# Will this change to a Trainium2 kernel pass its check?

The kernel runs 4 model parts in a row (eva02, gmlpl, whispd, pythia410) on the 8 cores of one Trainium2 chip. It is written with Tile and Bass and kept as a source tree under src/, which a build step joins into one file. The check builds it, runs it in the instruction-level simulator with the race detector on, and compares the outputs with a reference. The source before the change passes.

## The change

~~~diff
--- a/src/common/norm.py
+++ b/src/common/norm.py
@@ -33,7 +33,7 @@
     wait(nc.vector, t)
     t = buf.aggregated = s.dve(nc.vector.bn_aggr(out=buf.mv[:], in_=buf.st[:]))
     t = power(env, s, buf.mv[:, 1:2], eps, buf.power[:buf.rows, :], t, busy)
-    s.keep(t, buf.st, buf.power)
+    s.keep(t, buf.st, buf.mv, buf.power)
     return t
 def row_apply(env, s, buf, out, src, ready, free=None):
     nc = env.nc
--- a/src/common/own.py
+++ b/src/common/own.py
@@ -1,23 +1,21 @@
 from src.common.section import wait
-from src.common.warm import warm
 def pick(k, n, b, a=16):
     wide, at = k.picks[a]
     return wide[:, at - a * b:at - a * b + a * n]
-def sum_rows(env, s, k, ps, land, rows, n, a, bias=None, residual=None, free=None, warmers=0):
-    nc = env.nc
-    halves, width = ps.shape[1], ps.shape[2]
-    if not isinstance(residual, list):
-        residual = [(k.ident[:rows, :rows], residual)] if residual is not None else []
-    wait(nc.tensor, free)
-    seeds = [(k.ones[:, :rows], bias)] * (bias is not None) + residual
-    for h in range(halves):
+def seed_rows(env, s, ps, seeds, free=None):
+    wait(env.nc.tensor, free)
+    for h in range(ps.shape[1]):
         for i, (lhs, rhs) in enumerate(seeds):
-            nc.tensor.matmul(ps[:, h, :], lhsT=lhs, rhs=rhs[:, h * width:(h + 1) * width], start=i == 0, stop=False)
-    warm(env, s, k, warmers)
+            mm = env.nc.tensor.matmul(ps[:, h, :], lhsT=lhs, rhs=rhs[:, h * ps.shape[2]:(h + 1) * ps.shape[2]], start=i == 0, stop=False)
+    return s.pe(mm)
+def add_rows(env, s, k, ps, land, n, a, fresh=False):
     ticks = []
-    for h in range(halves):
+    for h in range(ps.shape[1]):
         for b in range(n):
-            mm = nc.tensor.matmul(ps[:, h, :], lhsT=pick(k, n, b, a), rhs=land[:, b, h * width:(h + 1) * width], start=not seeds and b == 0, stop=b == n - 1)
+            mm = env.nc.tensor.matmul(ps[:, h, :], lhsT=pick(k, n, b, a), rhs=land[:, b, h * ps.shape[2]:(h + 1) * ps.shape[2]], start=fresh and b == 0, stop=b == n - 1)
         ticks.append(s.pe(mm))
     return ticks
+def sum_rows(env, s, k, ps, land, n, a, seeds):
+    seed_rows(env, s, ps, seeds)
+    return add_rows(env, s, k, ps, land, n, a)
 
--- a/src/common/rows.py
+++ b/src/common/rows.py
@@ -1,7 +1,7 @@
 from concourse.mybir import AluOpType as Alu
 from concourse.mybir import ActivationFunctionType as Act
 from src.common.section import wait
-def turn_slots(env, s, k, rows, dst, banks, cols, gain, bias, on_act, follow, lag=2, free=None):
+def turn_slots(env, s, k, rows, dst, banks, cols, gain, bias, on_act, follow, lag=2, extra=None, free=None):
     nc, n, kts = env.nc, rows.shape[1], dst.shape[1]
     ready = []
     for kt in range(kts):
@@ -10,6 +10,8 @@
         for b in range(n):
             tr = nc.tensor.transpose(ps[:, b * 128:(b + 1) * 128], rows[:, b, kt * 128:(kt + 1) * 128], k.ident[:])
         t = s.pe(tr)
+        if kt == lag and extra:
+            extra()
         if kt >= lag:
             follow(kt - lag, ready[kt - lag])
         g, o = cols(gain, kt), cols(bias, kt)
--- a/src/eva02/own.py
+++ b/src/eva02/own.py
@@ -1,7 +1,7 @@
 from concourse.mybir import AluOpType as Alu
 from src.common.arena import BF16
 from src.common.norm import row_apply, row_stats
-from src.common.own import sum_rows
+from src.common.own import add_rows, seed_rows, sum_rows
 from src.common.section import wait
 from src.common.warm import warm
 from src.eva02 import config as c
@@ -9,7 +9,7 @@
     return x[:].bitcast(BF16)[:, 1::2]
 def sum_attention(env, s, p, k, w, pair):
     ps = env.arena.pair(pair, 512, w.own)
-    ticks = sum_rows(env, s, k, ps, w.land, w.own, w.n, 16, bias=p.brow[0][:], residual=w.xo)
+    ticks = sum_rows(env, s, k, ps, w.land, w.n, 16, [(k.ones[:, :w.own], p.brow[0]), (k.ident[:w.own, :w.own], w.xo)])
     s.keep(ticks[-1], w.land, w.xo, p.brow[0], k.picks[16][0], k.ident, k.ones)
     warm(env, s, k, 6 if w.name == "a" else 0)
     return ticks
@@ -26,13 +26,17 @@
 def low(env, s, w):
     t = s.pool(env.nc.gpsimd.tensor_tensor(out=w.xo[:], in0=w.x1[:], in1=high(w.x1), op=Alu.subtract))
     s.keep(t, w.x1, w.xo)
-def sum_ffn(env, s, p, k, w, pair, whole):
-    ps, eye = env.arena.pair(pair, 512, w.own), k.ident[:w.own, :w.own]
-    residual = [(eye, high(w.x1)), (eye, w.xo)] if whole else []
-    ticks = sum_rows(env, s, k, ps, w.land, w.own, w.n, 16, bias=p.brow[1][:], residual=residual, warmers=3 * whole)
-    s.keep(ticks[-1], w.land, p.brow[1], k.picks[16][0], k.ones)
+def seed_ffn(env, s, p, k, w, pair, whole):
+    eye = k.ident[:w.own, :w.own]
+    seeds = [(k.ones[:, :w.own], p.brow[1])] + [(eye, high(w.x1)), (eye, w.xo)] * whole
+    t = seed_rows(env, s, env.arena.pair(pair, 512, w.own), seeds)
+    s.keep(t, p.brow[1], k.ones, env.arena.pairs[pair])
     if whole:
-        s.keep(ticks[-1], w.x1, w.xo, k.ident)
+        s.keep(t, w.x1, w.xo, k.ident)
+def sum_ffn(env, s, k, w, pair):
+    ps = env.arena.pair(pair, 512, w.own)
+    ticks = add_rows(env, s, k, ps, w.land, w.n, 16)
+    s.keep(ticks[-1], w.land, k.picks[16][0])
     return ps, ticks
 def add_residual(env, s, w, ps, ticks, pair):
     for h in range(2):
--- a/src/eva02/steps.py
+++ b/src/eva02/steps.py
@@ -70,12 +70,12 @@
 def low(env, p, wave):
     with Section(env, f"eva_low_{wave}") as s:
         own.low(env, s, p.w[wave])
-def gate_slots(env, s, k, p, w, slots, pair_of=(0, 1, 0), beside=None):
+def gate_slots(env, s, k, p, w, slots, pair_of=(0, 1, 0), extra=None, beside=None):
     pairs = env.arena.pairs
     g = ffn.Gate(env, s, p, k, w, {i: pair_of[i] for i in slots})
     ready = None
     if 0 in slots:
-        ready = turn_slots(env, s, k, w.rows, w.ht, (4, 5, 6), p.cols2, "g_m", "b_m", (1, 3, 5), g.block)
+        ready = turn_slots(env, s, k, w.rows, w.ht, (4, 5, 6), p.cols2, "g_m", "b_m", (1, 3, 5), g.block, extra=extra)
         s.keep(ready[-3:], pairs[2], pairs[3])
         s.keep(ready, p.cols2.cols)
     else:
@@ -90,11 +90,12 @@
     if w.n - 1 in slots:
         t = shared_stats.turn_out(env, s, k, w.hst, w.st_rows, 6, st, ready)
         s.keep(t, pairs[3])
-def gate(env, k, p, wave, slots=None, idle=0):
-    w = p.w[wave]
+def gate(env, k, p, wave, slots):
     with Section(env, f"eva_gate_{wave}") as s:
-        warm(env, s, k, idle)
-        gate_slots(env, s, k, p, w, range(w.n) if slots is None else slots)
+        gate_slots(env, s, k, p, p.w[wave], slots)
+def gate_and_seeds(env, k, p, pair):
+    with Section(env, "eva_gate_b") as s:
+        gate_slots(env, s, k, p, p.w["b"], [0], extra=lambda: own.seed_ffn(env, s, p, k, p.w["a"], pair, True))
 def gate_last(env, last):
     with Section(env, "eva_gate_last") as s:
         last.start(s)
@@ -130,18 +131,20 @@
         done, mv = shared_stats.collect(env, s, k, w.st_all, w.mv, w.n, 6, c.EPS)
         s.keep(done, env.arena.pairs[3])
         s.keep(mv, w.mv)
+        warm(env, s, k, 4)
 def finish(env, k, p, wave, pair, norm, idle=0):
     w = p.w[wave]
     with Section(env, f"eva_out_{wave}") as s:
         warm(env, s, k, idle)
-        whole = wave == "a"
-        ps, ticks = own.sum_ffn(env, s, p, k, w, pair, whole)
-        if whole:
+        if wave == "a":
+            ps, ticks = own.sum_ffn(env, s, k, w, pair)
             done = own.copy_out(env, s, w, ps, norm.stats(s, ps, ticks, env.arena.pairs[pair]), pair)
+            norm.apply(s, w.out, done)
         else:
+            own.seed_ffn(env, s, p, k, w, pair, False)
+            ps, ticks = own.sum_ffn(env, s, k, w, pair)
             done = own.add_residual(env, s, w, ps, ticks, pair)
             norm.stats(s, w.out[:].rearrange("p (h n) -> p h n", h=2), [done, None], w.out)
-        norm.apply(s, w.out, done)
 def store(env, w):
     for i in w.slots:
         t = c.ORDER[i]
--- a/src/gmlpl/enter.py
+++ b/src/gmlpl/enter.py
@@ -5,10 +5,11 @@
         self.env, self.w = env, w
     def stats(self, s, sums, ticks, home):
         sums = [(sums[:c.OWN, 0, :], ticks[0]), (sums[:c.OWN, 1, :c.D - 512], ticks[1])]
-        self.ready = row_stats(self.env, s, self.w.ln, sums, c.EPS)
+        self.section, self.ready = s, row_stats(self.env, s, self.w.ln, sums, c.EPS)
         s.keep(self.w.ln.read, home)
         return self.w.ln.read
     def apply(self, s, x, ready):
-        done = row_apply(self.env, s, self.w.ln, self.w.xn[:], x[:c.OWN, :c.D], [self.ready, ready])
+        ready = [self.ready, ready] if s is self.section else None
+        done = row_apply(self.env, s, self.w.ln, self.w.xn[:], x[:c.OWN, :c.D], ready)
         s.keep(done, self.w.xn, x)
 
--- a/src/gmlpl/output.py
+++ b/src/gmlpl/output.py
@@ -19,10 +19,10 @@
     s.keep([x, y], a.pairs[pair])
     s.keep(t, w.u, p.wout)
     return [x, y]
-def own_rows(env, s, p, k, w, x, pair, free=None):
+def own_rows(env, s, p, k, w, x, pair):
     nc = env.nc
     ps = env.arena.pair(pair, 384, c.OWN)
-    ticks = sum_rows(env, s, k, ps, w.land, c.OWN, w.n, 16, bias=p.bout[:], residual=x, free=free)
+    ticks = sum_rows(env, s, k, ps, w.land, w.n, 16, [(k.ones[:, :c.OWN], p.bout), (k.ident[:c.OWN, :c.OWN], x)])
     s.keep(ticks[-1], w.land, p.bout, k.picks[16][0], k.ident, k.ones)
     wait(nc.vector, ticks[0])
     a = s.dve(nc.vector.tensor_copy(w.out[:, 0:384], ps[:, 0, :]))
--- a/src/gmlpl/spatial.py
+++ b/src/gmlpl/spatial.py
@@ -39,8 +39,9 @@
     wait(nc.tensor, free)
     mixed = []
     for m in range(c.CK):
+        nc.tensor.matmul(a.bank(banks[m], t1 - t0), lhsT=k.ones[:], rhs=p.bpos[:, t0:t1], start=True, stop=False)
+    for m in range(c.CK):
         ps = a.bank(banks[m], t1 - t0)
-        nc.tensor.matmul(ps, lhsT=k.ones[:], rhs=p.bpos[:, t0:t1], start=True, stop=False)
         for j in range(last + 1):
             lo = max(t0, j * 128)
             wait(nc.tensor, ready[j - w.tiles[0]] if j >= w.tiles[0] and m == 0 else None)
--- a/src/gmlpl/steps.py
+++ b/src/gmlpl/steps.py
@@ -40,9 +40,11 @@
     with Section(env, "gmlp_mix_a") as s:
         ps_done, mv = shared_stats.collect(env, s, k, w.st_all, w.mv, w.n, 6, c.EPS)
         s.keep(ps_done, pairs[3])
-        wait(env.nc.tensor, between(s))
+        done = between(s)
+        warm(env, s, k, 3)
+        wait(env.nc.tensor, done)
         env.fill.put(s, 3, (7, 3, 2))
-        warm(env, s, k, 3)
+        warm(env, s, k, 1)
         normed = spatial.norm_gate(env, s, p, w, mv)
         mixed = spatial.mix(env, s, p, k, w, (4, 5, 6), normed, ps_done)
         s.keep(mixed, pairs[2], pairs[3], w.u)
--- a/src/pythia410/output.py
+++ b/src/pythia410/output.py
@@ -39,8 +39,8 @@
 def finish(env, s, p, k, pair):
     nc = env.nc
     ps = env.arena.pair(pair, 512, c.OWN)
-    residual = [(k.ones[:, :c.OWN], p.brow[1]), (k.own[c.OWN][:], p.x)]
-    ticks = sum_rows(env, s, k, ps, p.land, c.OWN, 1, c.OWN, bias=p.brow[0][:], residual=residual)
+    ones = k.ones[:, :c.OWN]
+    ticks = sum_rows(env, s, k, ps, p.land, 1, c.OWN, [(ones, p.brow[0]), (ones, p.brow[1]), (k.own[c.OWN][:], p.x)])
     wait(nc.vector, ticks[0])
     a = s.dve(nc.vector.tensor_copy(p.yown[:, 0:512], ps[:, 0, :]))
     wait(nc.scalar, ticks[1])
--- a/src/schedule.py
+++ b/src/schedule.py
@@ -72,9 +72,9 @@
         eva.down(env, k, e, "a", idle=4)
         m.scatter(ea.part[:], a=16)
     wload.output_weights(env, w, stream, "co", after=ea.hidt)
-    eva.gate(env, k, e, "b", [0])
+    eva.gate_and_seeds(env, k, e, 1)
     with meet(env, "a", ga.rows[:], env.y0[0:2]) as m:
-        eva.finish(env, k, e, "a", 2, OwnNorm(env, ga))
+        eva.finish(env, k, e, "a", 1, OwnNorm(env, ga))
         m.gather(ga.xn[:], SPREAD, a=16)
         m.gather(ea.out[:], TO_DRAM, a=16)
     last = LastSlot(env, e, k, eb, 0)
@@ -94,26 +94,29 @@
     gmlp.project_main(env, k, g, "a")
     eva.collect_hidden(env, k, e, "b")
     EvaPieces(env, e, k, eb).down(env.fill)
-    with meet(env, "a", w.land[:, 0, :], ga.land[:], w.xb[:], eb.land[:], env.y1[0:2], w.mg[:], gb.rows[:]) as m:
+    with meet(env, "a", w.land[:, 0, :], ga.land[:], w.xb[:], env.y1[0:2], eb.land[:], w.mg[:]) as m:
         gmlp.mix(env, k, g, lambda s: normalize(env, s, eb, None))
         m.scatter(g.part3[:], whisp.TO_OWNERS, a=wc.OWN)
         gmlp.partials(env, k, g)
         m.scatter(ga.part[:], a=16)
         whisp.enter_rows(env, k, w, g.bout, 1)
         m.gather(w.y1[:], whisp.TO_ALL)
-        eva.pieces(env, len(env.fill.left), (7, 5))
-        m.scatter(eb.part[:], a=16)
+        eva.pieces(env, 3, (7, 5))
         gmlp.finish(env, k, g, "a", ea.out, 1)
         m.gather(ga.out[:], TO_DRAM, a=16)
         pload.keys(env, q, stream, pcache.CHUNKS, after=w.xb)
+        whisp.self_norm(env, k, w)
+        m.scatter(eb.part[:], a=16)
         pload.values(env, q, stream, 1)
         pload.down(env, q, stream, 1)
         whisp.self_attend(env, k, w)
         m.gather(w.mix[:], STATS)
-        eva.finish(env, k, e, "b", 2, OwnNorm(env, gb))
+    enter = Enter(env, g, k, gb)
+    with meet(env, "a", gb.rows[:], w.pays[:]) as m:
+        norm = OwnNorm(env, gb)
+        eva.finish(env, k, e, "b", 2, norm)
+        whisp.cross_enter(env, k, w, lambda s: norm.apply(s, eb.out, None))
         m.gather(gb.xn[:], SPREAD, a=16)
-    enter = Enter(env, g, k, gb)
-    with meet(env, "a", w.pays[:]) as m:
         whisp.cross_attend(env, k, w)
         m.scatter(w.pay[:], "R (S a) n -> S a R n", a=wc.OWN)
     pload.attention_weights(env, q, stream, after=w.mixt)
@@ -130,6 +133,7 @@
     with meet(env, "a", w.land[:, 0, :], w.y[:]) as m:
         whisp.feed_forward(env, k, w)
         m.scatter(w.pd[:], whisp.TO_OWNERS, a=wc.OWN)
+        whisp.seed_finish(env, k, w)
         gmlp.norm_gate(env, k, g, "b")
         pythia.turn_keys(env, k, q, pcache.CHUNKS[3:], (4, 5), (0, 1, 2))
         whisp.finish(env, k, w)
--- a/src/whispd/block.py
+++ b/src/whispd/block.py
@@ -28,7 +28,7 @@
     t = row_stats(env, s, buf, [(ps[:, h, :], ticks[h]) for h in range(2)], c.EPS)
     wait(env.nc.scalar, buf.read)
     high = s.act(env.nc.scalar.copy(halves(hi[:]), ps))
-    return row_apply(env, s, buf, halves(xn[:]), ps, [t, high])
+    return row_apply(env, s, buf, xn[:], hi[:], [t, high])
 def low_part(env, s, ps, hi, lo):
     low = s.dve(env.nc.vector.tensor_tensor(out=halves(lo[:]), in0=ps, in1=halves(hi[:]), op=Alu.subtract))
     s.keep(low, hi, lo)
--- a/src/whispd/enter.py
+++ b/src/whispd/enter.py
@@ -6,10 +6,10 @@
     nc = env.nc
     rows = env.y0[0:2].rearrange("s (r two) d -> (s r) two d", two=2)
     nc.sync.dma_start(out=p.x0[:], in_=rows[bass.ds(env.rank_on(nc.sync) * c.OWN, c.OWN), 1, 0:c.D])
-def own_rows(env, s, p, k, bias, pair, free=None):
+def own_rows(env, s, p, k, bias, pair):
     nc = env.nc
     ps = env.arena.pair(pair, 384, c.OWN)
-    ticks = sum_rows(env, s, k, ps, p.land, c.OWN, 1, c.OWN, bias=bias[:], residual=p.x0, free=free)
+    ticks = sum_rows(env, s, k, ps, p.land, 1, c.OWN, [(k.ones[:, :c.OWN], bias), (k.ident[:c.OWN, :c.OWN], p.x0)])
     s.keep(ticks[-1], p.land, p.x0, bias, k.picks[c.OWN][0], k.ident, k.ones)
     wait(nc.vector, ticks[0])
     a = s.dve(nc.vector.tensor_copy(p.y1[:, 0:384], ps[:, 0, :]))
--- a/src/whispd/steps.py
+++ b/src/whispd/steps.py
@@ -1,6 +1,6 @@
 from concourse.mybir import ActivationFunctionType as Act
 from src.common.norm import row_norm
-from src.common.own import sum_rows
+from src.common.own import add_rows, seed_rows
 from src.common.section import Section, wait
 from src.common.warm import prime, warm
 from src.whispd import config as c
@@ -12,27 +12,35 @@
     with Section(env, "whisp_enter") as s:
         warm(env, s, k, idle)
         enter.own_rows(env, s, p, k, bias, pair)
-def self_attend(env, k, p, idle=0):
+def self_norm(env, k, p):
+    with Section(env, "whisp_norm") as s:
+        t = row_norm(env, s, [p.ln[0]], [(p.xb[:], p.xn[:], None)], c.EPS)
+        s.keep(t, p.xb, p.xn)
+        env.fill.put(s, len(env.fill.left), (7, 5))
+        warm(env, s, k, 2)
+def self_attend(env, k, p):
     with Section(env, "whisp_self") as s:
-        warm(env, s, k, 10)
-        t = row_norm(env, s, [p.ln[0]], [(p.xb[:], p.xn[:], None)], c.EPS)
-        s.keep(t, p.xb)
-        ready = turn(env, s, p, k, p.xn, p.ht, (4, 6), "g_a", "b_a", t)
+        ready = turn(env, s, p, k, p.xn, p.ht, (4, 6), "g_a", "b_a", None)
         warm(env, s, k, 3)
         s.keep(ready, p.xn)
         prime(env, s, k, Act.Exp)
         got = self_attention.project(env, s, p, k, ready)
         self_attention.attend(env, s, p, k, *got)
+def cross_enter(env, k, p, beside):
+    with Section(env, "whisp_cross_in") as s:
+        ps = env.arena.pair(0, 384, c.T)
+        seed(env, k, ps, c.T, p.brow[0], [(k.ident[:c.T, :c.T], p.xb)])
+        s.keep(self_attention.turn_mix(env, s, p, k, 5), p.mixt)
+        s.keep(s.now("pe"), p.brow[0], p.xb, k.ones, env.arena.pairs[0])
+        beside(s)
 def cross_attend(env, k, p):
     a = env.arena
     with Section(env, "whisp_cross") as s:
         ps = a.pair(0, 384, c.T)
-        seed(env, k, ps, c.T, p.brow[0], [(k.ident[:c.T, :c.T], p.xb)])
-        u = self_attention.turn_mix(env, s, p, k, 5)
-        ticks = back(env, s, ps, p.mixt, p.wo, u)
-        s.keep(ticks[-1], p.mixt, p.wo, p.brow[0], p.xb, k.ones)
+        ticks = back(env, s, ps, p.mixt, p.wo, None)
+        s.keep(ticks[-1], p.mixt, p.wo)
         t = norm_sum(env, s, p.ln[1], ps, ticks, p.hi, p.xn)
-        env.fill.put(s, 1) or warm(env, s, k, 6)
+        warm(env, s, k, 6)
         ready = turn(env, s, p, k, p.xn, p.ht, (4, 6), "g_c", "b_c", t)
         low = low_part(env, s, ps, p.hi, p.lo)
         s.keep(ready, p.xn)
@@ -44,22 +52,21 @@
     a = env.arena
     with Section(env, "whisp_join") as s:
         prime(env, s, k, Act.Exp)
-        env.fill.put(s, 1)
+        env.fill.put(s, 2, (7, 6))
         ps = a.pair(0, 384, c.OWN)
         mine = k.own[c.OWN][:]
         seed(env, k, ps, c.OWN, p.brow[1], [(mine, p.hi), (mine, p.lo)])
         def beside():
             prime(env, s, k, Act.Gelu_apprx_tanh)
-            env.fill.put(s, 2, (7, 6))
+            env.fill.put(s, 1)
         t = cross_attention.join(env, s, p, beside)
         u = cross_attention.turn_mix(env, s, p, k, 4, t)
-        st = other.stats(s)
         ticks = back(env, s, ps, p.cmixt, p.wco, u)
         s.keep(ticks[-1], p.cmixt, p.wco, p.brow[1], p.hi, p.lo, k.own[c.OWN], k.ones)
         t = norm_sum(env, s, p.ln[2], ps, ticks, p.oh, p.xn2)
-        other.out(s, 5, st)
-        env.fill.put(s, len(env.fill.left), (7, 6))
+        env.fill.put(s, len(env.fill.left), (6, 7))
         low = low_part(env, s, ps, p.oh, p.ol)
+        other.out(s, 5, other.stats(s))
         s.keep(t, p.xn2)
         s.keep(low, a.pairs[0])
 def feed_forward(env, k, p, idle=0):
@@ -72,14 +79,17 @@
         warm(env, s, k, 1)
         ffn.down_partial(env, s, p, 2, hid, ready)
         s.keep(hid, env.arena.pairs[0], env.arena.pairs[1])
-def finish(env, k, p, idle=0):
+def seed_finish(env, k, p):
+    with Section(env, "whisp_seed") as s:
+        eye = k.ident[:c.OWN, :c.OWN]
+        t = seed_rows(env, s, env.arena.pair(0, 384, c.OWN), [(k.ones[:, :c.OWN], p.brow[2]), (eye, p.oh), (eye, p.ol)])
+        s.keep(t, p.oh, p.ol, p.brow[2], k.ident, k.ones, env.arena.pairs[0])
+def finish(env, k, p):
     nc, a = env.nc, env.arena
     with Section(env, "whisp_out") as s:
-        warm(env, s, k, idle)
         ps = a.pair(0, 384, c.OWN)
-        eye = k.ident[:c.OWN, :c.OWN]
-        ticks = sum_rows(env, s, k, ps, p.land, c.OWN, 1, c.OWN, bias=p.brow[2][:], residual=[(eye, p.oh), (eye, p.ol)])
-        s.keep(ticks[-1], p.land, p.oh, p.ol, p.brow[2], k.picks[c.OWN][0], k.ident, k.ones)
+        ticks = add_rows(env, s, k, ps, p.land, 1, c.OWN)
+        s.keep(ticks[-1], p.land, k.picks[c.OWN][0])
         wait(nc.vector, ticks[0])
         x = s.dve(nc.vector.tensor_copy(p.y2own[:, 0:384], ps[:, 0, :]))
         wait(nc.scalar, ticks[1])
~~~

## Review

The diff moves seed matmuls into earlier Sections and hands their tiles to s.keep, with ticks from s.pe (seed_rows) and s.now (cross_enter). The hunks import Section and wait from src/common/section.py. How does a Section turn keep and now into releases and waits, and what orders one Section after the next?

~~~text
$ cat -n src/common/section.py | sed -n '1,75p'
1	from collections import namedtuple
2	Tick = namedtuple("Tick", "line n")
3	class Line:
4	    def __init__(self, tc, name, step=1):
5	        self.sem, self.step, self.n = tc.alloc_semaphore(name), step, 0
6	    def mark(self, inst):
7	        inst.then_inc(self.sem, self.step)
8	        self.n += self.step
9	        return Tick(self, self.n)
10	    @property
11	    def now(self):
12	        return Tick(self, self.n)
13	def flat(ticks):
14	    for t in ticks:
15	        if isinstance(t, (list, tuple)) and not isinstance(t, Tick):
16	            yield from flat(t)
17	        elif t is not None:
18	            yield t
19	def wait(engine, *ticks):
20	    top = {}
21	    for t in flat(ticks):
22	        if t.n > top.get(t.line, 0):
23	            top[t.line] = t.n
24	    for line, n in top.items():
25	        engine.wait_ge(line.sem, n)
26	class Section:
27	    def __init__(self, env, name):
28	        self.env, self.name, self.done = env, name, {}
29	        self.lines, self.kept, self.used, self.primed = env.lines, {}, {}, None
30	    def __enter__(self):
31	        for line in self.lines.values():
32	            line.n = 0
33	        self.guard = self.env.tc.tile_critical(name=self.name, done=self.done)
34	        self.guard.__enter__()
35	        return self
36	    def __exit__(self, *error):
37	        if error[0] is None:
38	            self.env.fill.settle(self)
39	            for (_, line), (tensor, n) in self.kept.items():
40	                self.done.setdefault((line.sem, n), []).append(tensor[:])
41	            for line in self.lines.values():
42	                if line.n:
43	                    self.done.setdefault((line.sem, line.n), [])
44	        return self.guard.__exit__(*error)
45	    def pe(self, inst):
46	        return self.lines["pe"].mark(inst)
47	    def act(self, inst):
48	        return self.lines["act"].mark(inst)
49	    def dve(self, inst):
50	        return self.lines["dve"].mark(inst)
51	    def pool(self, inst):
52	        return self.lines["pool"].mark(inst)
53	    def now(self, name):
54	        return self.lines[name].now
55	    def keep(self, ticks, *tensors):
56	        for tick in flat([ticks]):
57	            for tensor in tensors:
58	                key = tensor.name, tick.line
59	                if tick.n > self.kept.get(key, (None, 0))[1]:
60	                    self.kept[key] = tensor, tick.n
~~~

Section lines 30-44 set each line's count to 0 on entry and pass a done map of (semaphore, count) to tensors to tile_critical; those lines did not show what orders one Section after the next. Following tile_critical from line 33: what does the documentation say of done and of waits between critical sections?

~~~text
$ grep -rnE 'tile_critical|critical section|done=|\bdone\b' docs
(library or docs, not printed)
~~~

The grep pointed to docs/trainium-docs/programming-models/02-tile.md lines 118 to 160 for the rules of a critical section: counts run from the entry, and a tile listed under more than one key counts as done once every one of those values is reached. Which accesses does Tile order between sections given done?

~~~text
$ cat -n docs/trainium-docs/programming-models/02-tile.md | sed -n '116,168p'
(library or docs, not printed)
~~~

By that page, with done= Tile holds an instruction of the body until prior work on the tensors that it accesses is over, and holds code after the body that relies on what the body did with a listed tile until that tile's value is reached; the order among the body's own instructions is left to the kernel. The diff leaves seeds standing in env.arena.pair(0) and pair(1) across Sections. Which PSUM banks do pair, pairs and bank cover?

~~~text
$ cat -n src/common/arena.py | sed -n '1,70p'
1	from concourse import mybir
2	BF16, F32, U8 = mybir.dt.bfloat16, mybir.dt.float32, mybir.dt.uint8
3	WIDTH = {BF16: 2, F32: 4, U8: 1}
4	BASE = 16512
5	TOP = 229312
6	HOME = (0, 0, 1, 1, 2, 2, 3, 4)
7	class Zone:
8	    def __init__(self, nc, name, start, end):
9	        self.nc, self.name, self.start, self.end, self.at, self.high = nc, name, start, end, start, start
10	    def take(self, name, shape, dtype=BF16):
11	        size = WIDTH[dtype]
12	        for n in shape[1:]:
13	            size *= n
14	        size = (size + 31) // 32 * 32
15	        assert self.at + size <= self.end, f"zone {self.name}: {name} needs {size} bytes, {self.end - self.at} left"
16	        tensor = self.nc.alloc_sbuf_tensor_at(name, list(shape), dtype, offset=self.at)
17	        self.at += size
18	        self.high = max(self.high, self.at)
19	        return tensor
20	    def rewind(self, to=None):
21	        self.at = self.start if to is None else to
22	class Arena:
23	    def __init__(self, nc, zones):
24	        self.nc = nc
25	        assert nc.sbuf_base <= BASE
26	        self.slab = nc.alloc_sbuf_tensor("arena", [128, TOP - nc.sbuf_base], U8)
27	        at, self.zones = BASE, {}
28	        for name, size in zones:
29	            self.zones[name] = Zone(nc, name, at, at + size)
30	            at += size
31	        assert at <= TOP, f"zones reach {at - TOP} bytes past the end"
32	        self.pairs = [nc.alloc_psum_tensor(f"banks{i}", [128, 1 + (i < 3), 512], F32) for i in range(5)]
33	    def __getitem__(self, name):
34	        return self.zones[name]
35	    def homes(self, banks):
36	        return [self.pairs[i] for i in sorted({HOME[b] for b in banks})]
37	    def bank(self, i, n=512, rows=128):
38	        return self.pairs[HOME[i]][:rows, i % 2 if i < 6 else 0, :n]
39	    def bank16(self, i, n=1024, rows=128):
40	        return self.pairs[HOME[i]][:].bitcast(BF16)[:rows, i % 2 if i < 6 else 0, :n]
41	    def pair(self, i, n=512, rows=128):
42	        return self.pairs[i][:rows, :, :n]
~~~

The diff inserts and moves calls to warm and env.fill, in join a fill between a seed and its closing matmul; warm comes from src/common/warm.py. Which bank does warm write, and what do put and settle do to it?

~~~text
$ cat -n src/common/warm.py | sed -n '1,60p'
1	from src.common.section import wait
2	BANK = 7
3	def warm(env, s, k, n):
4	    if not n:
5	        return None
6	    from_ident = k.ident[:].unsqueeze(1).to_broadcast([128, 4, 128])
7	    wait(env.nc.tensor, s.used.get(BANK))
8	    for _ in range(n):
9	        mm = env.nc.tensor.matmul(env.arena.bank(BANK), lhsT=k.ident[:], rhs=from_ident, start=True, stop=True)
10	    t = s.pe(mm)
11	    s.keep(t, k.ident, *env.arena.homes([BANK]))
12	    return t
13	def prime(env, s, k, func):
14	    wait(env.nc.scalar, s.primed)
15	    s.primed = s.act(env.nc.scalar.activation(out=k.prime[:], in_=k.ones[:, :1], func=func))
16	    s.keep(s.primed, k.prime, k.ones)
17	class Fill:
18	    def __init__(self, env):
19	        self.env, self.left, self.held = env, [], []
20	    def add(self, work, needs=False):
21	        self.left.append((work, needs))
22	    def put(self, s, n=1, banks=(BANK,), hold=False):
23	        found = bool(self.left)
24	        for i in range(min(n, len(self.left))):
25	            bank = banks[i % len(banks)]
26	            work, needs = self.left.pop(0)
27	            self.settle(s, None if needs else bank)
28	            wait(self.env.nc.tensor, *(s.used.values() if needs else [s.used.get(bank)]))
29	            body = work(s, bank)
30	            next(body)
31	            self.held.append((bank, body))
32	            if not hold:
33	                self.settle(s, bank)
34	        return found
35	    def settle(self, s, bank=None):
36	        for held in [h for h in self.held if bank in (None, h[0])]:
37	            self.held.remove(held)
38	            try:
39	                next(held[1])
40	            except StopIteration as stop:
41	                s.used[held[0]] = stop.value
42	                s.keep(stop.value, *self.env.arena.homes([held[0]]))
~~~

Arena lines 6 and 32-42 gave pair 0 as banks 0 and 1, pair 1 as 2 and 3, pair 2 as 4 and 5; warm writes bank 7, and Fill.put waits on s.used. Hazards: overwritten seeds, banks of moved fills, bias-first mix banks, lost waits in the split normalization. Does norm.py list each tensor that row_apply reads in the next Section?

~~~text
$ cat -n src/common/norm.py | sed -n '1,75p'
1	from concourse.mybir import AluOpType as Alu
2	from src.common.arena import F32
3	from src.common.section import wait
4	STATS = 6
5	def chunks(n, most=512):
6	    parts = -(-n // most)
7	    while n % parts:
8	        parts += 1
9	    return parts, n // parts
10	class NormBuffers:
11	    def __init__(self, zone, name, rows, n, power):
12	        self.power = power
13	        parts, _ = chunks(n)
14	        self.rows = rows
15	        self.st = zone.take(f"{name}_st", [rows, parts, STATS], F32)
16	        self.mv = zone.take(f"{name}_mv", [rows, 2], F32)
17	def power(env, s, x, eps, power, ready, busy=False):
18	    nc = env.nc
19	    engine, mark = (nc.gpsimd, s.pool) if busy else (nc.vector, s.dve)
20	    wait(engine, ready)
21	    wait(nc.gpsimd, mark(engine.tensor_scalar(out=x, in0=x, scalar1=eps, scalar2=None, op0=Alu.add)))
22	    return s.pool(nc.gpsimd.tensor_tensor(out=x, in0=x, in1=power, op=Alu.pow))
23	def row_stats(env, s, buf, src, eps, ready=None, busy=False):
24	    nc = env.nc
25	    if not isinstance(src, list):
26	        parts, width = chunks(src.shape[-1])
27	        src = [(src[:, i * width:(i + 1) * width], ready) for i in range(parts)]
28	    buf.read = []
29	    for i, (piece, tick) in enumerate(src):
30	        wait(nc.vector, tick)
31	        t = s.dve(nc.vector.bn_stats(out=buf.st[:, i, :], in_=piece))
32	        buf.read.append(t)
33	    wait(nc.vector, t)
34	    t = buf.aggregated = s.dve(nc.vector.bn_aggr(out=buf.mv[:], in_=buf.st[:]))
35	    t = power(env, s, buf.mv[:, 1:2], eps, buf.power[:buf.rows, :], t, busy)
36	    s.keep(t, buf.st, buf.power)
37	    return t
38	def row_apply(env, s, buf, out, src, ready, free=None):
39	    nc = env.nc
40	    wait(nc.vector, ready, free)
41	    t = s.dve(nc.vector.tensor_scalar(out=out, in0=src, scalar1=buf.mv[:, 0:1], scalar2=buf.mv[:, 1:2], op0=Alu.subtract, op1=Alu.mult))
42	    s.keep(t, buf.mv)
43	    return t
44	def row_norm(env, s, bufs, jobs, eps):
45	    stats, out = [], []
46	    for i, (src, _, ready) in enumerate(jobs):
47	        stats.append(row_stats(env, s, bufs[i], src, eps, ready))
48	        if i:
49	            out.append(row_apply(env, s, bufs[i - 1], jobs[i - 1][1], jobs[i - 1][0], stats[i - 1]))
50	    out.append(row_apply(env, s, bufs[len(jobs) - 1], jobs[-1][1], jobs[-1][0], stats[-1]))
51	    return out
~~~

norm.py lines 34-36 and 40-43 showed that row_apply reads buf.mv alone besides src; the diff's keep lists mv at power's final Pool tick, so the split has its wait for mv. The diff seeds pair 1 inside eva_gate_b. Which pairs and banks does gate_slots use for slot 0?

~~~text
$ cat -n src/eva02/steps.py | sed -n '73,152p'
73	def gate_slots(env, s, k, p, w, slots, pair_of=(0, 1, 0), beside=None):
74	    pairs = env.arena.pairs
75	    g = ffn.Gate(env, s, p, k, w, {i: pair_of[i] for i in slots})
76	    ready = None
77	    if 0 in slots:
78	        ready = turn_slots(env, s, k, w.rows, w.ht, (4, 5, 6), p.cols2, "g_m", "b_m", (1, 3, 5), g.block)
79	        s.keep(ready[-3:], pairs[2], pairs[3])
80	        s.keep(ready, p.cols2.cols)
81	    else:
82	        for kt in range(c.KT):
83	            g.block(kt)
84	    prime(env, s, k, Act.Silu)
85	    env.rank_on(env.nc.vector)
86	    for i in slots:
87	        st = g.activate(i)
88	    if beside:
89	        beside()
90	    if w.n - 1 in slots:
91	        t = shared_stats.turn_out(env, s, k, w.hst, w.st_rows, 6, st, ready)
92	        s.keep(t, pairs[3])
93	def gate(env, k, p, wave, slots=None, idle=0):
94	    w = p.w[wave]
95	    with Section(env, f"eva_gate_{wave}") as s:
96	        warm(env, s, k, idle)
97	        gate_slots(env, s, k, p, w, range(w.n) if slots is None else slots)
98	def gate_last(env, last):
99	    with Section(env, "eva_gate_last") as s:
100	        last.start(s)
101	def finish_last(env, last):
102	    with Section(env, "eva_gate_out") as s:
103	        last.finish(s)
104	def gate_and_sums(env, k, p, pair):
105	    w = p.w["b"]
106	    with Section(env, "eva_gate_a") as s:
107	        ticks = []
108	        def sums():
109	            ticks.extend(own.sum_attention(env, s, p, k, w, pair))
110	            s.keep(ticks, env.arena.pairs[pair])
111	        gate_slots(env, s, k, p, p.w["a"], range(2), beside=sums)
112	def down(env, k, p, wave, slots=None, idle=0):
113	    w, pairs = p.w[wave], env.arena.pairs
114	    slots = range(w.n) if slots is None else slots
115	    with Section(env, f"eva_down_{wave}") as s:
116	        warm(env, s, k, idle)
117	        ready = None
118	        if 0 in slots:
119	            ps_done, mv = shared_stats.collect(env, s, k, w.st_all, w.mv, w.n, 6, c.EPS)
120	            s.keep(ps_done, pairs[3])
121	            warm(env, s, k, 8)
122	            ready = ffn.norm_hidden(env, s, p, k, w, mv, (4, 5, 6), ps_done)
123	            s.keep(s.now("act"), p.cols2.cols)
124	        used = {}
125	        for i in slots:
126	            used[i] = ffn.down_slot(env, s, p, w, i, i % 2, ready, used.get(i - 2))
127	def collect_hidden(env, k, p, wave):
128	    w = p.w[wave]
129	    with Section(env, f"eva_norm_{wave}") as s:
130	        done, mv = shared_stats.collect(env, s, k, w.st_all, w.mv, w.n, 6, c.EPS)
131	        s.keep(done, env.arena.pairs[3])
132	        s.keep(mv, w.mv)
133	def finish(env, k, p, wave, pair, norm, idle=0):
134	    w = p.w[wave]
135	    with Section(env, f"eva_out_{wave}") as s:
136	        warm(env, s, k, idle)
137	        whole = wave == "a"
138	        ps, ticks = own.sum_ffn(env, s, p, k, w, pair, whole)
139	        if whole:
140	            done = own.copy_out(env, s, w, ps, norm.stats(s, ps, ticks, env.arena.pairs[pair]), pair)
141	        else:
142	            done = own.add_residual(env, s, w, ps, ticks, pair)
143	            norm.stats(s, w.out[:].rearrange("p (h n) -> p h n", h=2), [done, None], w.out)
144	        norm.apply(s, w.out, done)
145	def store(env, w):
146	    for i in w.slots:
147	        t = c.ORDER[i]
148	        env.nc.sync.dma_start(out=env.outs[0][t * 128:(t + 1) * 128, :], in_=env.y0[i])
~~~

Lines 73-92 showed slot 0 of gate_slots on banks 4, 5, 6 and pair 0, so pair 1 seems unshared in that Section, ffn.Gate being unread. The diff also delays pieces past pload.keys, moves fills on banks 6 and 7 in join, reorders spatial.mix and seeds pair 0 ahead of turn_keys. Where are those defined, and which banks do the calls name?

~~~text
$ grep -rnE 'fill\.(put|add)\(|turn_keys\(|def mix\(|spatial\.mix\(|arena\[|rewind\(|def (join|turn_mix|keys|pieces|norm_gate)\(|join\(|zone\.rewind|alias' src
src/gmlpl/plan.py:29:            a["wave_" + w].rewind()
src/gmlpl/steps.py:32:def norm_gate(env, k, p, wave):
src/gmlpl/steps.py:38:def mix(env, k, p, between):
src/gmlpl/steps.py:44:        env.fill.put(s, 3, (7, 3, 2))
src/gmlpl/steps.py:47:        mixed = spatial.mix(env, s, p, k, w, (4, 5, 6), normed, ps_done)
src/gmlpl/pieces.py:10:            env.fill.add(lambda s, bank, kt=kt: self.turn(s, bank, kt))
src/gmlpl/pieces.py:12:            env.fill.add(lambda s, bank, i=i: self.gate(s, bank, i), needs=i == 0)
src/gmlpl/pieces.py:14:            env.fill.add(lambda s, bank, m=m: self.main(s, bank, m))
src/gmlpl/pieces.py:68:            fill.add(lambda s, bank, m=m: self.mix(s, bank, m))
src/gmlpl/pieces.py:71:                fill.add(lambda s, bank, i=i, h=h: self.partial(s, bank, i, h), needs=i + h == 0)
src/gmlpl/pieces.py:72:    def mix(self, s, bank, m):
src/gmlpl/spatial.py:21:def norm_gate(env, s, p, w, ready):
src/gmlpl/spatial.py:35:def mix(env, s, p, k, w, banks, ready, free=None):
src/schedule.py:124:        whisp.join(env, k, w, enter)
src/schedule.py:127:    pythia.turn_keys(env, k, q, pcache.CHUNKS[:3])
src/schedule.py:134:        pythia.turn_keys(env, k, q, pcache.CHUNKS[3:], (4, 5), (0, 1, 2))
src/schedule.py:161:        k = Constants(env, env.arena["const"])
src/schedule.py:164:        env.block_diagonal = env.arena["wave_a"].end - 9216
src/common/arena.py:20:    def rewind(self, to=None):
src/whispd/self_attention.py:59:def turn_mix(env, s, p, k, bank, free=None):
src/whispd/source.py:8:            fill.add(lambda s, bank, kt=kt: self.turn(s, bank, kt))
src/whispd/source.py:11:                fill.add(lambda s, bank, g=g, h=h: self.keys(s, bank, g, h), needs=g + h == 0)
src/whispd/source.py:13:            fill.add(lambda s, bank, i=i: self.values(s, bank, i))
src/whispd/source.py:26:    def keys(self, s, bank, g, h):
src/whispd/plan.py:26:        a["side"].rewind(at)
src/whispd/plan.py:33:        a["side"].rewind(at)
src/whispd/plan.py:45:        zone = env.arena["main"]
src/whispd/plan.py:46:        zone.rewind(env.main_free)
src/whispd/plan.py:50:        zone.rewind(at)
src/whispd/plan.py:52:        zone.rewind(at)
src/whispd/plan.py:59:        zone.rewind(at)
src/whispd/plan.py:76:        zone = env.arena["wave_a"]
src/whispd/plan.py:78:        zone.rewind(start)
src/whispd/plan.py:80:        zone.rewind(start)
src/whispd/plan.py:83:        zone.rewind(start)
src/whispd/plan.py:85:        zone.rewind(start)
src/whispd/steps.py:35:        env.fill.put(s, 1) or warm(env, s, k, 6)
src/whispd/steps.py:43:def join(env, k, p, other):
src/whispd/steps.py:47:        env.fill.put(s, 1)
src/whispd/steps.py:53:            env.fill.put(s, 2, (7, 6))
(70 lines in all)
~~~

The grep named schedule.py lines 124, 127 and 134 and gmlpl/pieces.py lines 10-14, with (4, 5), (0, 1, 2) at line 134 but not the parameters of turn_keys. The diff moves Enter, the scatter of eb.part and the pieces between Sections. In schedule.py, what stands between each seed and its closing sum, and which loads now precede delayed pieces?

~~~text
$ cat -n src/schedule.py | sed -n '68,145p'
68	        eva.pieces(env, len(env.fill.left))
69	        eva.own_norm(env, k, e, "b", 2)
70	        m.gather(eb.xn[:], SPREAD, a=16)
71	    with meet(env, "a", ea.land[:]) as m:
72	        eva.down(env, k, e, "a", idle=4)
73	        m.scatter(ea.part[:], a=16)
74	    wload.output_weights(env, w, stream, "co", after=ea.hidt)
75	    eva.gate(env, k, e, "b", [0])
76	    with meet(env, "a", ga.rows[:], env.y0[0:2]) as m:
77	        eva.finish(env, k, e, "a", 2, OwnNorm(env, ga))
78	        m.gather(ga.xn[:], SPREAD, a=16)
79	        m.gather(ea.out[:], TO_DRAM, a=16)
80	    last = LastSlot(env, e, k, eb, 0)
81	    with meet(env, "b", eb.st_all[:]) as m:
82	        eva.gate(env, k, e, "b", [1])
83	        eva.gate_last(env, last)
84	        gmlp.ahead(env, k, g)
85	        eva.finish_last(env, last)
86	        m.gather(eb.st_rows[:], STATS)
87	    with meet(env, "a", ga.st_all[:]) as m:
88	        gmlp.project_in(env, k, g, "a", main=False)
89	        m.gather(ga.st_rows[:], STATS)
90	    wenter.residual_rows(env, w)
91	    eva.store(env, ea)
92	    pload.values(env, q, stream, 0)
93	    pload.down(env, q, stream, 0)
94	    gmlp.project_main(env, k, g, "a")
95	    eva.collect_hidden(env, k, e, "b")
96	    EvaPieces(env, e, k, eb).down(env.fill)
97	    with meet(env, "a", w.land[:, 0, :], ga.land[:], w.xb[:], eb.land[:], env.y1[0:2], w.mg[:], gb.rows[:]) as m:
98	        gmlp.mix(env, k, g, lambda s: normalize(env, s, eb, None))
99	        m.scatter(g.part3[:], whisp.TO_OWNERS, a=wc.OWN)
100	        gmlp.partials(env, k, g)
101	        m.scatter(ga.part[:], a=16)
102	        whisp.enter_rows(env, k, w, g.bout, 1)
103	        m.gather(w.y1[:], whisp.TO_ALL)
104	        eva.pieces(env, len(env.fill.left), (7, 5))
105	        m.scatter(eb.part[:], a=16)
106	        gmlp.finish(env, k, g, "a", ea.out, 1)
107	        m.gather(ga.out[:], TO_DRAM, a=16)
108	        pload.keys(env, q, stream, pcache.CHUNKS, after=w.xb)
109	        pload.values(env, q, stream, 1)
110	        pload.down(env, q, stream, 1)
111	        whisp.self_attend(env, k, w)
112	        m.gather(w.mix[:], STATS)
113	        eva.finish(env, k, e, "b", 2, OwnNorm(env, gb))
114	        m.gather(gb.xn[:], SPREAD, a=16)
115	    enter = Enter(env, g, k, gb)
116	    with meet(env, "a", w.pays[:]) as m:
117	        whisp.cross_attend(env, k, w)
118	        m.scatter(w.pay[:], "R (S a) n -> S a R n", a=wc.OWN)
119	    pload.attention_weights(env, q, stream, after=w.mixt)
120	    pload.up(env, q, stream)
121	    gmlp.store(env, ga)
122	    pload.bias_rows(env, q, stream)
123	    with meet(env, "a", w.xn[:], gb.st_all[:]) as m:
124	        whisp.join(env, k, w, enter)
125	        m.gather(w.xn2[:], whisp.TO_ALL)
126	        m.gather(gb.st_rows[:], STATS)
127	    pythia.turn_keys(env, k, q, pcache.CHUNKS[:3])
128	    eva.columns(env, k, q.cols)
129	    pcache.clear(env, q)
130	    with meet(env, "a", w.land[:, 0, :], w.y[:]) as m:
131	        whisp.feed_forward(env, k, w)
132	        m.scatter(w.pd[:], whisp.TO_OWNERS, a=wc.OWN)
133	        gmlp.norm_gate(env, k, g, "b")
134	        pythia.turn_keys(env, k, q, pcache.CHUNKS[3:], (4, 5), (0, 1, 2))
135	        whisp.finish(env, k, w)
136	        m.gather(w.y2own[:], whisp.TO_ALL)
137	    pcache.tables(env, q)
138	    GmlpPieces(env, g, k, gb).output(env.fill)
139	    eva.pieces(env, 3)
140	    with meet(env, "a", env.y0[2:5], gb.land[:], q.land[:, 0, :], env.y1[2:4], q.y[:]) as m:
141	        m.gather(eb.out[:], TO_DRAM, a=16)
142	        pythia.tokens(env, k, q, w.y)
143	        eva.pieces(env, len(env.fill.left))
144	        m.scatter(gb.part[:], a=16)
145	        pythia.attend(env, k, q)
~~~

schedule.py lines 133-135 put gmlp.norm_gate and pythia.turn_keys between the new seed_finish and whisp.finish; by the diff, the keys of line 108 load before the delayed pieces, and the Enter of line 115 is handed to join at line 124. Whether loads overlap eva bytes was not shown. From the hunks of join and cross_enter: do join or turn_mix touch banks 6 or 7, and is each bank listed?

~~~text
$ grep -rnE 'bank\(|bank16\(|pairs\[|homes\(|s\.used|def (join|turn_mix|turn|back|seed)\(|k\.ident|take\("?.*(xn|ln|mixt)"' src/whispd
src/whispd/self_attention.py:14:    ps = a.bank(6, c.COLS, c.T)
src/whispd/self_attention.py:25:    banks = [a.bank(h, c.T, c.HALF) for h in range(c.HEADS)]
src/whispd/self_attention.py:41:    pt = a.bank16(4, c.HEADS * c.HALF, c.T).rearrange("p (h t) -> p h t", h=c.HEADS)
src/whispd/self_attention.py:44:        tr = nc.tensor.transpose(pt[:, h, :], p.p[:, h, :], k.ident[:c.HALF, :c.HALF])
src/whispd/self_attention.py:50:    out = a.bank(5, c.COLS, c.HALF).rearrange("p (h e) -> p h e", h=c.HEADS)
src/whispd/self_attention.py:56:    s.keep(t, k.half, p.mask, *p.q, *p.kt, p.v, p.p, p.pt, k.ident)
src/whispd/self_attention.py:59:def turn_mix(env, s, p, k, bank, free=None):
src/whispd/self_attention.py:61:    ps = env.arena.bank16(bank, c.KT * c.T).rearrange("p (k h t) -> p k h t", k=c.KT, h=2)
src/whispd/self_attention.py:66:            tr = nc.tensor.transpose(ps[:, kt, half, :], rows[:, half, kt * 128:(kt + 1) * 128], k.ident[:c.HALF, :c.HALF])
src/whispd/self_attention.py:70:    s.keep(t, p.mg, k.ident)
src/whispd/self_attention.py:71:    s.keep(u, *env.arena.homes([bank]))
src/whispd/source.py:14:    def turn(self, s, bank, kt):
src/whispd/source.py:16:        ps = self.env.arena.bank16(bank, c.SRC)
src/whispd/source.py:18:            tr = nc.tensor.transpose(ps[:, i * 128:(i + 1) * 128], p.mem[:, i, kt * 128:(kt + 1) * 128], self.k.ident[:])
src/whispd/source.py:23:        s.keep(t, p.mem, self.k.ident)
src/whispd/source.py:28:        ps, cols = self.env.arena.bank(bank, 384, m), slice(h * 384, (h + 1) * 384)
src/whispd/source.py:40:        ps = self.env.arena.bank(bank, c.COLS)
src/whispd/steps.py:30:        seed(env, k, ps, c.T, p.brow[0], [(k.ident[:c.T, :c.T], p.xb)])
src/whispd/steps.py:43:def join(env, k, p, other):
src/whispd/steps.py:64:        s.keep(low, a.pairs[0])
src/whispd/steps.py:74:        s.keep(hid, env.arena.pairs[0], env.arena.pairs[1])
src/whispd/steps.py:80:        eye = k.ident[:c.OWN, :c.OWN]
src/whispd/steps.py:82:        s.keep(ticks[-1], p.land, p.oh, p.ol, p.brow[2], k.picks[c.OWN][0], k.ident, k.ones)
src/whispd/steps.py:87:        s.keep([x, y], p.y2own, a.pairs[0])
src/whispd/enter.py:13:    s.keep(ticks[-1], p.land, p.x0, bias, k.picks[c.OWN][0], k.ident, k.ones)
src/whispd/enter.py:18:    s.keep([a, b], p.y1, env.arena.pairs[pair])
src/whispd/block.py:8:def turn(env, s, p, k, src, dst, banks, gain, bias, ready, free=None):
src/whispd/block.py:13:        ps = env.arena.bank16(bank, len(kts) * rows).rearrange("p (k r) -> p k r", r=rows)
src/whispd/block.py:15:            tr = nc.tensor.transpose(ps[:, i, :], src[:, kt * 128:(kt + 1) * 128], k.ident[:rows, :rows])
src/whispd/block.py:24:        s.keep(u, *env.arena.homes([bank]), p.cols.cols)
src/whispd/block.py:25:    s.keep(t, k.ident)
src/whispd/block.py:41:        ps = env.arena.bank(banks[g], n, m)
src/whispd/block.py:47:        s.keep(t, *env.arena.homes([banks[g]]))
src/whispd/block.py:50:def seed(env, k, ps, rows, row, residuals, free=None):
src/whispd/block.py:58:def back(env, s, ps, at, w, ready):
src/whispd/ffn.py:9:        ps = env.arena.bank(banks[m], c.T)
src/whispd/ffn.py:33:    s.keep([a, b], p.pd, env.arena.pairs[pair])
src/whispd/cross_attention.py:10:    out = a.bank(6, c.COLS, c.T).rearrange("p (h e) -> p h e", h=c.HEADS)
src/whispd/cross_attention.py:26:    def turn(h):
src/whispd/cross_attention.py:27:        pt = a.bank16(2 * h, c.ST * c.T).rearrange("p (s t) -> p s t", s=c.ST)
(49 lines in all)
~~~

self_attention.py lines 70-71 list mg, k.ident and the home of the bank passed in (5 in the hunk) inside turn_mix; join's own banks were cut off, so bank 6 there stays open. From schedule.py lines 104-116 and 134: where do the keys, eva's down tiles and w.pays lie, since pieces now follow pload.keys and finish now follows the pays opening, and what are turn_keys' parameters?

~~~text
$ grep -rnE 'def turn_keys|pays|main_free|def keys\(|block_diagonal|take\(.*(key|hidt|down)|\.(wd|wdown|down|hidt|keys|k) = |= (env\.arena|a|env\.arena)\["|Arena\(' src
src/gmlpl/plan.py:9:        t = a["front"].take
src/gmlpl/plan.py:10:        env.gmlp_weights = a["front"].at
src/gmlpl/plan.py:13:        at = a["front"].at
src/gmlpl/plan.py:20:        t = a["link"].take
src/gmlpl/plan.py:31:        self.part3 = a["wave_a"].take("g_part3", [96, c.D])
src/schedule.py:116:    with meet(env, "a", w.pays[:]) as m:
src/schedule.py:164:        env.block_diagonal = env.arena["wave_a"].end - 9216
src/common/env.py:10:        self.arena = Arena(tc.nc, zones)
src/whispd/source.py:6:        self.env, self.nc, self.p, self.k = env, env.nc, p, k
src/whispd/source.py:26:    def keys(self, s, bank, g, h):
src/whispd/plan.py:8:        t = a["side"].take
src/whispd/plan.py:11:        env.whisp_kept = a["side"].at
src/whispd/plan.py:14:        self.wdown = t("w_wdown", [128, c.FK, c.D])
src/whispd/plan.py:15:        at = a["side"].at
src/whispd/plan.py:23:        at = a["side"].at
src/whispd/plan.py:29:        at = env.whisp_outputs = a["side"].at
src/whispd/plan.py:32:        end = a["side"].at
src/whispd/plan.py:45:        zone = env.arena["main"]
src/whispd/plan.py:46:        zone.rewind(env.main_free)
src/whispd/plan.py:51:        self.pays = t("w_pays", [c.OWN, 8, c.PAY], F32)
src/whispd/plan.py:76:        zone = env.arena["wave_a"]
src/whispd/plan.py:77:        t, start = zone.take, env.block_diagonal
src/whispd/cross_attention.py:49:    stats = p.pays[:, :, c.COLS // 2:].rearrange("p (i j) s -> p i j s", i=2)
src/whispd/cross_attention.py:69:        heads = p.pays[:, 4 * i:4 * i + 4, :c.COLS // 2].bitcast(BF16).rearrange("p j (h e) -> p j h e", h=3)
src/whispd/cross_attention.py:73:    s.keep(done, p.pays, p.fm)
src/pythia410/plan.py:8:        zone = a["wave_a"]
src/pythia410/plan.py:12:        assert zone.at <= env.block_diagonal
src/pythia410/plan.py:13:        zone.rewind(env.block_diagonal)
src/pythia410/plan.py:17:        self.wdown = [None, a["front"].take("p_wdown1", [128, c.FK, c.D // 2])]
src/pythia410/plan.py:20:        self.wdown[0] = a["front"].take("p_wdown0", [128, c.FK, c.D // 2])
src/pythia410/plan.py:22:        zone = a["side"]
src/pythia410/plan.py:41:        zone = a["main"]
src/pythia410/plan.py:42:        zone.rewind(env.main_free)
src/pythia410/steps.py:5:def turn_keys(env, k, p, chunks, banks=(4, 6), on_act=(1,)):
src/pythia410/cache.py:5:def turn_keys(env, s, p, k, chunks, banks, on_act, free=None):
src/pythia410/load.py:4:def keys(env, p, stream, chunks, after=None):
src/eva02/front.py:28:        self.env, self.s, self.p, self.k = env, s, p, k
src/eva02/plan.py:8:        t = a["front"].take
src/eva02/plan.py:22:        self.wdown = t("e_wdown", [c.FFW, c.FFK, c.D])
src/eva02/plan.py:23:        t = a["main"].take
(43 lines in all)
~~~

pythia410/steps.py line 5 names banks and on_act, so line 134 uses banks 4 and 5, not pair 0; eva's e_wdown and the keys' exact overlap were not shown. cross_attention.py lines 49-73 read w.pays, seemingly in join. Following the hunk that moves the fill on banks (7, 6) ahead of join: does join use bank 6 or a stale count around beside?

~~~text
$ cat -n src/whispd/cross_attention.py | sed -n '5,84p'
5	from src.common.section import wait
6	from src.whispd import config as c
7	def attend(env, s, p, k, queries):
8	    nc, a = env.nc, env.arena
9	    stats = p.pay[:, c.COLS // 2:]
10	    out = a.bank(6, c.COLS, c.T).rearrange("p (h e) -> p h e", h=c.HEADS)
11	    scored, expd, turned, copied, valued = [], [], [], [], []
12	    wait(nc.tensor, queries)
13	    for h in range(c.HEADS):
14	        g, r = c.head_rows(h)
15	        for i in range(2):
16	            mm = nc.tensor.matmul(a.pair(h, 384, c.T)[:, i, :], lhsT=p.q[g][r:r + 64, :], rhs=p.ckt[g][r:r + 64, i * 384:(i + 1) * 384], start=True, stop=True)
17	        scored.append(s.pe(mm))
18	    env.fill.put(s, 1, hold=True)
19	    for h in range(c.HEADS):
20	        ps = a.pair(h, 384, c.T)
21	        wait(nc.vector, scored[h])
22	        top = s.dve(nc.vector.tensor_reduce(out=stats[:, h:h + 1], in_=ps, axis=AX.XY, op=Alu.max, negate=True))
23	        wait(nc.scalar, top)
24	        expd.append(s.act(nc.scalar.activation(out=p.cp[h][:].rearrange("p (i n) -> p i n", i=2), in_=ps, func=Act.Exp, bias=stats[:, h:h + 1], accum_out=stats[:, 3 + h:4 + h])))
25	    env.fill.settle(s)
26	    def turn(h):
27	        pt = a.bank16(2 * h, c.ST * c.T).rearrange("p (s t) -> p s t", s=c.ST)
28	        wait(nc.tensor, expd[h])
29	        for i in range(c.ST):
30	            tr = nc.tensor.transpose(pt[:, i, :], p.cp[h][:, i * 128:(i + 1) * 128], k.ident[:c.T, :c.T])
31	        turned.append(s.pe(tr))
32	        wait(nc.vector, turned[h], valued[h - 2] if h > 1 else None)
33	        copied.append(s.dve(nc.vector.tensor_copy(p.cpt[h % 2][:], pt)))
34	    def values(h):
35	        wait(nc.tensor, copied[h])
36	        for i in range(c.ST):
37	            mm = nc.tensor.matmul(out[:, h, :], lhsT=p.cpt[h % 2][:, i, :], rhs=p.cv[:, i, h * 64:(h + 1) * 64], start=i == 0, stop=i == c.ST - 1)
38	        valued.append(s.pe(mm))
39	    turn(0), turn(1), values(0), turn(2), values(1), values(2)
40	    wait(nc.vector, expd)
41	    r = s.dve(nc.vector.reciprocal(p.sum[:], stats[:, 3:6]))
42	    wait(nc.vector, r, valued[-1])
43	    done = s.dve(nc.vector.tensor_tensor(out=p.pay[:, :c.COLS // 2].bitcast(BF16).rearrange("p (h e) -> p h e", h=c.HEADS), in0=out, in1=p.sum[:].unsqueeze(2).to_broadcast([c.T, c.HEADS, 64]), op=Alu.mult))
44	    s.keep(valued[-1], *p.q, *p.ckt, p.cv, *p.cp, *p.cpt, k.ident)
45	    s.keep(done, p.pay, p.sum, *a.pairs[:4])
46	    return done
47	def join(env, s, p, beside):
48	    nc = env.nc
49	    stats = p.pays[:, :, c.COLS // 2:].rearrange("p (i j) s -> p i j s", i=2)
50	    neg, tot = stats[:, :, :, 0:3], stats[:, :, :, 3:6]
51	    view = lambda i, n: p.fm[:, i, :n * 12].rearrange("p (i j s) -> p i j s", i=n, j=4)
52	    low, w, den = view(0, 1), view(1, 2), view(2, 1)
53	    both = [c.OWN, 2, 4, 3]
54	    def dve(inst):
55	        t = s.dve(inst)
56	        wait(nc.vector, t)
57	        return t
58	    dve(nc.vector.tensor_tensor(out=low, in0=neg[:, 0:1], in1=neg[:, 1:2], op=Alu.min))
59	    t = dve(nc.vector.tensor_tensor(out=w, in0=low.to_broadcast(both), in1=neg, op=Alu.subtract))
60	    wait(nc.scalar, t)
61	    wait(nc.vector, s.act(nc.scalar.activation(out=p.fm[:, 1, :], in_=p.fm[:, 1, :], func=Act.Exp)))
62	    beside()
63	    dve(nc.vector.tensor_tensor(out=w, in0=w, in1=tot, op=Alu.mult))
64	    dve(nc.vector.tensor_tensor(out=den, in0=w[:, 0:1], in1=w[:, 1:2], op=Alu.add))
65	    dve(nc.vector.reciprocal(p.fm[:, 3, :12], p.fm[:, 2, :12]))
66	    dve(nc.vector.tensor_tensor(out=w, in0=w, in1=view(3, 1).to_broadcast(both), op=Alu.mult))
67	    for i in range(2):
68	        share = p.fm[:, 1, i * 12:(i + 1) * 12].rearrange("p (j h) -> p j h", j=4).unsqueeze(3).to_broadcast([c.OWN, 4, 3, 64])
69	        heads = p.pays[:, 4 * i:4 * i + 4, :c.COLS // 2].bitcast(BF16).rearrange("p j (h e) -> p j h e", h=3)
70	        t = s.dve(nc.vector.tensor_tensor(out=p.cmix[:, i, :].rearrange("p (j h e) -> p j h e", j=4, h=3), in0=heads, in1=share, op=Alu.mult))
71	    wait(nc.vector, t)
72	    done = s.dve(nc.vector.tensor_tensor(out=p.cmix[:, 0, :], in0=p.cmix[:, 0, :], in1=p.cmix[:, 1, :], op=Alu.add))
73	    s.keep(done, p.pays, p.fm)
74	    return done
75	def turn_mix(env, s, p, k, bank, ready, free=None):
76	    nc = env.nc
77	    ps = env.arena.bank16(bank, c.KT * c.OWN).rearrange("p (k t) -> p k t", k=c.KT)
78	    wait(nc.tensor, ready, free)
79	    for kt in range(c.KT):
80	        tr = nc.tensor.transpose(ps[:, kt, :], p.cmix[:, 0, kt * 128:(kt + 1) * 128], k.ident[:c.OWN, :c.OWN])
81	    t = s.pe(tr)
82	    wait(nc.vector, t)
83	    u = s.dve(nc.vector.tensor_copy(p.cmixt[:], ps))
84	    s.keep(t, p.cmix, k.ident)
~~~

Lines 47-73 answer the question: outside beside, join touches no PSUM bank and waits on its own ticks, so an early fill on bank 6 meets nobody there; attend's held fill at line 18 is settled at line 25. Open remain the bytes of the keys against eva's tiles, ffn.Gate and spatial.mix bodies.

## Verdict

1. The change seeds PSUM sums in earlier Sections, splits gb's normalization over two, and delays fills and loads. Before, each seed and sum shared one Section.
2. Seeds: eva_gate_b seeds pair 1 (banks 2, 3; arena.py 32-42) while gate_slots names pair 0 and banks 4, 5, 6 (eva02/steps.py 73-79). seed_ffn lists pairs[1] at its PE tick, and add_rows uses start=False. Pair 0 of whisp_seed survives turn_keys, whose arguments are banks 4, 5 (pythia410/steps.py 5). cross_enter turns in bank 5 and lists it (self_attention.py 70-71). warm writes bank 7. ffn.Gate and gmlp.norm_gate are unread; a clash is unlikely.
3. Normalization: row_apply reads only mv besides src (norm.py 41); mv is now listed at the Pool tick, so Tile adds the wait.
4. Fills: join uses no PSUM (cross_attention.py 47-73); attend's held fill on bank 7 settles at line 25; put waits on s.used. stats now follows every piece.
5. The meet order matches the new transfers (schedule.py 97-116); gb.xn's gather needs nothing later.
6. Open: pload.keys precedes delayed eva pieces, with zone bytes unread; spatial.mix seeds banks 4, 5, 6, which are distinct. whispd normalizes the bf16 copy, likely within tolerance.
7. The heaviest risk, seeds overwritten between Sections, does not fire on the lines read.

Forecast: passes.

## The check

~~~text
tile_stack_eva02_gmlpl_whispd_pythia410.py: 50 modules, 2673 lines
Relative error of output 0 in the simulator: 5.331e-03
Relative error of output 1 in the simulator: 6.434e-03
Relative error of output 2 in the simulator: 7.829e-03
Relative error of output 3 in the simulator: 8.282e-03
1 passed
~~~

## What the pass rests on

The check passed, with relative errors from 5.331e-03 to 8.282e-03, so the open hazards did not fire. Safety rests most on the seeds of wave a standing in pair 1 while eva_gate_b fills pair 0. Gate in eva02/ffn.py was unread: where does it write its pair, with which start flags, and who reads it within the Section?

~~~text
$ cat -n src/eva02/ffn.py | sed -n '1,60p'
1	from concourse.mybir import AluOpType as Alu
2	from concourse.mybir import ActivationFunctionType as Act
3	from src.common import shared_stats
4	from src.common.section import wait
5	from src.common.warm import prime, warm
6	from src.eva02 import config as c
7	class Gate:
8	    def __init__(self, env, s, p, k, w, pair_of, free=None):
9	        self.env, self.s, self.p, self.w, self.pair_of, self.done = env, s, p, w, pair_of, {}
10	        nc = env.nc
11	        for i, pair in pair_of.items():
12	            for g in range(2):
13	                nc.tensor.matmul(env.arena.pair(pair, c.FF)[:, g, :], lhsT=k.ones[:], rhs=p.bgu[:, g, :], start=True, stop=False)
14	        s.keep(s.now("pe"), k.ones)
15	    def part(self, i, kt):
16	        nc, p, w = self.env.nc, self.p, self.w
17	        ps = self.env.arena.pair(self.pair_of[i], c.FF)
18	        for g in range(2):
19	            mm = nc.tensor.matmul(ps[:, g, :], lhsT=w.ht[:, kt, i * 128:(i + 1) * 128], rhs=p.wgu[:, kt, g, :], start=False, stop=kt == c.KT - 1)
20	        if kt == c.KT - 1:
21	            self.done[i] = self.s.pe(mm)
22	            self.s.keep(self.done[i], w.ht, p.wgu, p.bgu)
23	    def block(self, kt, ready=None):
24	        wait(self.env.nc.tensor, ready)
25	        first, *rest = self.pair_of
26	        self.part(first, kt)
27	        for i in rest:
28	            for j in (kt,) if kt < c.KT - 2 else (c.KT - 2, c.KT - 1) if kt == c.KT - 1 else ():
29	                self.part(i, j)
30	    def silu(self, i):
31	        nc, p, s = self.env.nc, self.p, self.s
32	        wait(nc.scalar, self.done.get(i))
33	        t = s.act(nc.scalar.activation(out=p.silu[i % 2][:], in_=self.env.arena.pair(self.pair_of[i], c.FF)[:, 0, :], func=Act.Silu))
34	        s.keep(t, p.silu[i % 2])
35	        return t
36	    def multiply(self, i, silu):
37	        nc, p, w, s = self.env.nc, self.p, self.w, self.s
38	        ps = self.env.arena.pair(self.pair_of[i], c.FF)
39	        wait(nc.vector, silu)
40	        hid = s.dve(nc.vector.tensor_tensor(out=w.hid[:, i, :], in0=ps[:, 1, :], in1=p.silu[i % 2][:], op=Alu.mult))
41	        wait(nc.vector, hid)
42	        st = s.dve(nc.vector.bn_stats(out=w.hst[:, i, :], in_=w.hid[:, i, :]))
43	        s.keep(hid, self.env.arena.pairs[self.pair_of[i]], p.silu[i % 2])
44	        s.keep(st, w.hid, w.hst)
45	        return st
46	    def activate(self, i):
47	        return self.multiply(i, self.silu(i))
48	class LastSlot:
49	    def __init__(self, env, p, k, w, pair):
50	        self.env, self.p, self.k, self.w, self.pair, self.i = env, p, k, w, pair, w.n - 1
51	    def start(self, s):
52	        self.gate = Gate(self.env, s, self.p, self.k, self.w, {self.i: self.pair})
53	        for kt in range(c.KT):
54	            self.gate.block(kt)
55	        prime(self.env, s, self.k, Act.Silu)
56	        s.keep([self.gate.done[self.i], self.gate.silu(self.i)], self.env.arena.pairs[self.pair])
57	    def finish(self, s):
58	        self.gate.s = s
59	        st = self.gate.multiply(self.i, None)
60	        s.keep(shared_stats.turn_out(self.env, s, self.k, self.w.hst, self.w.st_rows, 6, st), self.env.arena.pairs[3])
~~~

ffn.py line 13 writes each gate pair's bias with start=True in the constructor, lines 19 and 31-40 add to it with start=False and read it by ScalarE and VectorE. The seeds come after that constructor and before block 0. What does the check report when the seeds of wave a lie in pair 0, which the gate of slot 0 fills?

The seeds of wave a stand in pair 1 from eva_gate_b to eva_out_a, while Gate sums slot 0 in pair 0 (ffn.py lines 13-22). With pair 0 instead, seed_ffn overwrites the gate bias on the own rows with start=True, then Gate.part adds its products there with start=False. The gate should then read bias, residual and products mixed, and add_rows should later add to that mixture. So numbers, not orders, should be wrong.

~~~diff
--- a/src/schedule.py
+++ b/src/schedule.py
@@ -72,9 +72,9 @@
         eva.down(env, k, e, "a", idle=4)
         m.scatter(ea.part[:], a=16)
     wload.output_weights(env, w, stream, "co", after=ea.hidt)
-    eva.gate_and_seeds(env, k, e, 1)
+    eva.gate_and_seeds(env, k, e, 0)
     with meet(env, "a", ga.rows[:], env.y0[0:2]) as m:
-        eva.finish(env, k, e, "a", 1, OwnNorm(env, ga))
+        eva.finish(env, k, e, "a", 0, OwnNorm(env, ga))
         m.gather(ga.xn[:], SPREAD, a=16)
         m.gather(ea.out[:], TO_DRAM, a=16)
     last = LastSlot(env, e, k, eb, 0)
~~~

The build should succeed, with no race or deadlock reported, and the comparison with the reference should fail with wrong values, output 0 likely having a relative error far above the 5.331e-03 of the passing run.

~~~text
tile_stack_eva02_gmlpl_whispd_pythia410.py: 50 modules, 2673 lines
E   concourse.bass_interp.WorkerFailure: Worker process crashed during simulation: 1 (exit code 1), 2 (exit code 1), 3 (exit code 1), 4 (exit code 1), 5 (exit code 1), 7 (exit code 1), 8 (exit code 1)
E   Worker 1 raised RuntimeError: I-1711: start=True matmul into banks0 clears the has_written bits of its PSUM bank on partitions 0-31 while an accumulation group is still open there (no stop=True yet): that group's next start=False matmul would overwrite its partial sums instead of accumulating
E   caused by RuntimeError: in instruction I-1711: OpDebugInfo(OpDebugInfoData { op_name: None, tensorizer_id: None, filename: Some("tile_stack_eva02_gmlpl_whispd_pythia410.py"), lineno: Some(1367), bass_funcname: Some("common_own__seed_rows"), kernel_name: Some("test_tile_stack_eva02_gmlpl_whispd_pythia410:timed_kernel"), 
E   (The other workers' errors are in this exception's `raised`, and on stderr.)
1 failed
~~~

## Why

In src/eva02/steps.py, gate_and_seeds issues wave a's seeds inside eva_gate_b. They lie in pair 1, while Gate sums slot 0 in pair 0, and add_rows continues them in eva_out_a with start=False. With pair 1 the check passed. With pair 0 the run stopped in seed_rows, at a start=True matmul into banks0 while an accumulation group was open there. The runs isolate neither the listing of buf.mv nor the moved fills.

The verdict was right; the try slipped in expecting wrong numbers. Gate starts its sums in its constructor (src/eva02/ffn.py line 13) and stops them at the last kt (line 19); the seeds came between, and the simulator raised an error.

In these runs, wave a's seeds, begun with start=True, held in a pair with no gate group open and failed where one was still open.

Read before the verdict: src/common/section.py:1-75, docs/trainium-docs/programming-models/02-tile.md:116-168, src/common/arena.py:1-70, src/common/warm.py:1-60, src/common/norm.py:1-75, src/eva02/steps.py:73-152, src/schedule.py:68-145, src/whispd/cross_attention.py:5-84.
